# Will this change to a Trainium2 kernel pass its check?

The kernel runs 3 model parts in a row (pe, gru, lumina) on the 8 cores of one Trainium2 chip. It is written with Tile and Bass and kept as a source tree under src/, which a build step joins into one file. The check builds it, runs it in the instruction-level simulator with the race detector on, and compares the outputs with a reference. The source before the change passes.

## The change

~~~diff
--- a/src/common/banks.py
+++ b/src/common/banks.py
@@ -11,7 +11,7 @@
     ("score", (3, 4, 5), "att", "att", ("max_first",)),
     ("out", (6, 7), "att", "att", ()),
     ("own", (1, 2), "att", "att", ("max", "max_first")),
-    ("mod", (0,), "att", "att", ("max",)),
+    ("mod", (5,), "att", "att", ("score",)),
     ("wo", (0, 1, 2, 3), "wo", "wo", ()),
     ("norm_b", (0, 1), "wo", "wo", ("wo",)),
     ("wo_b", (6,), "wo", "wo", ()),
--- a/src/pe/layer.py
+++ b/src/pe/layer.py
@@ -46,19 +46,13 @@
     projected.late[1] = load_behind_projections
     def after_maxes():
         own.append(output.Own(k, loads.own, s.wide.read[s.wide.count - 1]))
-        def column(j):
-            k.pe.after(*s.narrow.read[s.narrow.count - 1])
-            k.mod = mod.columns(k, silu, (j,))
-        calls = [*(lambda j=j: column(j) for j in range(9)), lambda: own.append(mod.keep(k, k.mod))]
-        for i, call in enumerate(own[0].calls()):
-            calls.insert(2 * i, call)
-        return calls
+        return own[0].calls()
     attention.run(k, projected, s, after_maxes)
-    own, read = own
-    k.pe.after(k.dve, read)
+    k.mod = mod.columns(k, silu, range(9))
+    read = mod.keep(k, k.mod)
     k.x.arrived(k.sp, "mix2")
     k.stream.each(down_tail, 4, 1, [(k.pe, k.mod)])
-    h2 = output.run(k, own.mark, lambda count: warm(k, banks.of("warm_wo"), count))
+    h2 = output.run(k, own[0].mark, lambda count: warm(k, banks.of("warm_wo"), count))
     tables.use(k, tables.GELU)
     mod.send(k, read, h2)
     act, x2_mark = mlp.up(k, h2)
~~~

## Review

The diff moves the mod columns from the after_maxes calls, where they stood between and after the own-block calls, to after attention.run, and changes the PSUM bank row for mod from bank 0 to bank 5 with score as its guard. How does src/common/banks.py turn such a row into banks, and what do the last fields of a row mean?

~~~text
$ cat -n src/common/banks.py | sed -n '1,80p'
1	from src.common.stages import STAGES
2	ROWS = (
3	    ("tile", (0, 1), "start", "qkv", ()),
4	    ("q", (2,), "start", "qkv", ()),
5	    ("k", (3,), "start", "qkv", ()),
6	    ("pair", (4, 5), "start", "qkv", ()),
7	    ("v", (6,), "start", "qkv", ()),
8	    ("spare", (7,), "start", "qkv", ()),
9	    ("max", (0, 1, 2), "att", "att", ()),
10	    ("max_first", (1, 2, 3, 4), "att", "att", ("max",)),
11	    ("score", (3, 4, 5), "att", "att", ("max_first",)),
12	    ("out", (6, 7), "att", "att", ()),
13	    ("own", (1, 2), "att", "att", ("max", "max_first")),
14	    ("mod", (0,), "att", "att", ("max",)),
15	    ("wo", (0, 1, 2, 3), "wo", "wo", ()),
16	    ("norm_b", (0, 1), "wo", "wo", ("wo",)),
17	    ("wo_b", (6,), "wo", "wo", ()),
18	    ("norm", (4, 5), "wo", "wo", ()),
19	    ("warm_wo", (3,), "wo", "wo", ("wo",)),
20	    ("up", (0, 1, 2, 3, 6, 7, 4, 5), "up", "up", ()),
21	    ("down", (0, 1, 2, 3), "down", "down", ()),
22	    ("rows0", (4, 7), "gru_out", "gru_out", ()),
23	    ("gate_rx", (0, 1), "gru", "gru", ()),
24	    ("gate_z", (2, 3), "gru", "gru", ()),
25	    ("gate_h", (4,), "gru", "gru", ()),
26	    ("state", (5, 6), "down", "gru", ()),
27	    ("warm_gru", (7,), "gru", "gru", ()),
28	    ("shift", (7, 3), "gru", "gru", ("gate_z", "warm_gru")),
29	    ("angles", (1,), "gru", "gru", ("gate_rx",)),
30	    ("late", (1, 3), "gru", "gru_out", ("gate_rx", "gate_z", "shift", "angles")),
31	    ("norm_x", (0, 2), "gru_out", "l_in", ()),
32	    ("rows1_late", (5,), "gru_out", "l_in", ()),
33	    ("down_last", (5,), "l_in", "l_in", ("rows1_late",)),
34	    ("warm_in", (3,), "l_in", "l_in", ()),
35	    ("pack", (0, 1, 2), "l_qkv", "l_qkv", ()),
36	    ("mean", (3, 4), "l_qkv", "l_qkv", ()),
37	    ("rows0_last", (5,), "l_qkv", "l_qkv", ()),
38	    ("l_v", (6, 7), "l_qkv", "l_qkv", ()),
39	    ("l_score", (0, 1, 2), "l_att", "l_att", ()),
40	    ("l_max", (3, 4, 5), "l_att", "l_att", ()),
41	    ("l_out", (3, 4, 5), "l_att", "l_att", ("l_max",)),
42	    ("l_row", (6, 7), "l_att", "l_att", ()),
43	    ("warm_att", (7,), "l_att", "l_att", ("l_row",)),
44	    ("early", (7,), "l_att", "l_att", ("l_row", "warm_att")),
45	    ("part", (0, 1, 2, 6), "l_wo", "l_wo", ()),
46	    ("sum", (7, 0), "l_wo", "l_wo", ("part",)),
47	    ("rows1_early", (2,), "l_wo", "l_wo", ("part",)),
48	    ("l_norm", (3, 4), "l_wo", "l_wo", ()),
49	    ("warm_wo2", (5,), "l_wo", "l_wo", ()),
50	    ("gate", (0, 2), "l_ff", "l_ff", ()),
51	    ("gated", (1, 6), "l_ff", "l_ff", ()),
52	    ("part2", (3, 4, 5, 7), "l_down", "l_down", ()),
53	    ("sum2", (0, 6), "l_down", "l_down", ()),
54	    ("rows2", (1, 2), "l_down", "l_down", ()),
55	)
56	def checked(rows):
57	    stage, table = STAGES.index, {}
58	    for i, (name, banks, first, last, _) in enumerate(rows):
59	        for other, others, a, b, _ in rows[:i]:
60	            meet = stage(first) <= stage(b) and stage(a) <= stage(last) and set(banks) & set(others)
61	            assert not meet or other in rows[i][4], (other, name)
62	        table[name] = banks
63	    return table
64	TABLE = checked(ROWS)
65	def of(name):
66	    banks = TABLE[name]
67	    return banks[0] if len(banks) == 1 else banks
~~~

The rows are checked by stage and banks: a shared bank in overlapping stages needs only the earlier name in the last field, so mod on 5 with score listed builds this table; norm holds 4 and 5 in the next stage, wo. From the diff's second hunk: in src/pe/layer.py, what runs before and after attention.run and which waits stand there?

~~~text
$ cat -n src/pe/layer.py | sed -n '1,80p'
1	from src.common import banks, consts, tables, vectors
2	from src.common.lines import Batch
3	from src.common.warm import warm
4	from src.gru import layer as gru_layer
5	from src.lumina import layer as lumina_layer
6	from src.lumina import load as lumina_load
7	from src.lumina import mod
8	from src.pe import attention, first, load, mlp, output, project
9	from src.pe.config import TILES
10	class Loads:
11	    def __init__(self, k):
12	        tc = k.tc
13	        self.early, self.late, self.consts, self.qkv = (Batch(tc, n) for n in ("early", "late", "consts", "qkv"))
14	        self.angles, self.own = Batch(tc, "angles"), Batch(tc, "own")
15	        self.x = [Batch(tc, f"x{t}") for t in range(TILES)]
16	def start(k):
17	    loads = Loads(k)
18	    load.x_and_weights(k, loads.x, loads.qkv)
19	    consts.load(k, loads.consts)
20	    tables.use(k, tables.GATES)
21	    vectors.load_early(k, loads.early)
22	    load.angles(k, loads.angles)
23	    vectors.load_late(k, loads.late)
24	    return loads
25	def run(k):
26	    nc, sb = k.nc, k.sb
27	    loads = start(k)
28	    loads.x[TILES - 1].done(k.sp)
29	    up, (down, down_tail, down_last) = load.up_weights(k), load.down_weights(k)
30	    for key, out, in_ in (*load.output_weights(k), *up[:6]):
31	        k.stream.push(key, out, in_)
32	    projected, s = first.run(k, loads)
33	    k.pe.after(k.act, projected.tables)
34	    k.cols = vectors.turn(k, loads.late, project.BANK_SPARE)
35	    silu = mod.condition(k, (k.pool, k.cols))
36	    own = []
37	    def load_behind_projections():
38	        k.sp.after(k.pe, projected.last)
39	        k.sp.after(k.pe, projected.turns[2, 0].turned)
40	        k.sp.after(k.dve, projected.turns[2, 0].raw)
41	        k.pool.after(k.dve, projected.turns[2, 0].raw)
42	        k.sp.after(k.pool, k.pool.mark(nc.gpsimd.memset(sb.pe_xo[:, 1], 0.0)))
43	        load.own_rows(k, loads.own)
44	        for key, out, in_ in (*lumina_load.mod_weights(k), *up[6:], *down, *down_last):
45	            k.stream.push(key, out, in_)
46	    projected.late[1] = load_behind_projections
47	    def after_maxes():
48	        own.append(output.Own(k, loads.own, s.wide.read[s.wide.count - 1]))
49	        def column(j):
50	            k.pe.after(*s.narrow.read[s.narrow.count - 1])
51	            k.mod = mod.columns(k, silu, (j,))
52	        calls = [*(lambda j=j: column(j) for j in range(9)), lambda: own.append(mod.keep(k, k.mod))]
53	        for i, call in enumerate(own[0].calls()):
54	            calls.insert(2 * i, call)
55	        return calls
56	    attention.run(k, projected, s, after_maxes)
57	    own, read = own
58	    k.pe.after(k.dve, read)
59	    k.x.arrived(k.sp, "mix2")
60	    k.stream.each(down_tail, 4, 1, [(k.pe, k.mod)])
61	    h2 = output.run(k, own.mark, lambda count: warm(k, banks.of("warm_wo"), count))
62	    tables.use(k, tables.GELU)
63	    mod.send(k, read, h2)
64	    act, x2_mark = mlp.up(k, h2)
65	    tables.use(k, tables.GATES)
66	    for line in (k.act, k.dve):
67	        k.x.departed(line, k.x.sent)
68	    gru_layer.prefetch(k, lumina_load.projection_weights(k))
69	    lumina_layer.prefetch_early(k)
70	    k.gains = mod.gains(k)
71	    entry = gru_layer.Entry(k, gru_layer.small_loads(k, [(k.pe, k.wo_done)]))
72	    angles = lumina_layer.Angles(k)
73	    y = mlp.down(k, act, x2_mark, entry.chunk)
74	    return y, lambda: mlp.last_product(k), entry, angles
~~~

The old column(j) called k.pe.after on the last s.narrow.read before each mod product, and PE waited on the DVE keep before output.run; the change drops both. Hazards opened: mod against the last score readers in bank 5, norm (4, 5) against keep, the weights' release through k.mod, and ordering of sends. Where are mod, score, norm and their banks used in src/?

~~~text
$ grep -rnE 'banks\.of\("?(mod|score|norm|max|max_first|wo|own|out|norm_b|wo_b|warm_wo)"?\)|def (columns|keep|send|condition|gains)\b|k\.mod\b|mod\.keep' src
src/pe/layer.py:51:            k.mod = mod.columns(k, silu, (j,))
src/pe/layer.py:52:        calls = [*(lambda j=j: column(j) for j in range(9)), lambda: own.append(mod.keep(k, k.mod))]
src/pe/layer.py:60:    k.stream.each(down_tail, 4, 1, [(k.pe, k.mod)])
src/pe/layer.py:61:    h2 = output.run(k, own.mark, lambda count: warm(k, banks.of("warm_wo"), count))
src/pe/attention.py:5:BANKS_NARROW, BANKS_WIDE, BANKS_FIRST = banks.of("max")[:1], banks.of("max")[1:2], banks.of("max_first")[::2]
src/pe/attention.py:6:BANKS_SCORE, BANKS_OUT, BANKS_EARLY = banks.of("score"), banks.of("out"), banks.of("tile")
src/gru/layer.py:42:    def keep(self):
src/gru/state.py:6:def columns(matrix, parity, groups=slice(0, GROUPS)):
src/gru/state.py:45:def keep(k, g, s):
src/common/results.py:7:    def send(self, k, at, n, src, *ready):
src/common/exchange.py:6:    def send(self, key, dst, src, behind=None, **pattern):
src/lumina/reduce.py:12:def send(k, key, spreads, behind):
src/lumina/mod.py:4:BANK = banks.of("mod")
src/lumina/mod.py:8:def condition(k, cols):
src/lumina/mod.py:25:def columns(k, silu, blocks):
src/lumina/mod.py:29:def keep(k, mark):
src/lumina/mod.py:32:def send(k, read, past):
src/lumina/mod.py:36:def gains(k):
~~~

src/lumina/mod.py line 4 takes the bank, and columns, keep and send are at its lines 25 to 32; attention takes narrow from the first max bank and score from its three. In src/lumina/mod.py, which tile do columns and keep use, on which engines, and does columns wait on anything before writing the bank?

~~~text
$ cat -n src/lumina/mod.py | sed -n '1,50p'
1	from src.common import banks, vectors
2	from src.common.names import ACT, P
3	from src.lumina.config import GAIN_A, GAIN_M, KC, SHIFT_A
4	BANK = banks.of("mod")
5	def vector(k, which, c=0, count=1):
6	    at = KC * which + c
7	    return k.sb.l_mod[:, :, :].rearrange("p r j -> p (r j)")[:, at : at + count]
8	def condition(k, cols):
9	    nc, sb = k.nc, k.sb
10	    cond = vectors.col(k, "lumina_cond", 0, KC)
11	    k.act.after(*cols)
12	    k.pool.after(*cols)
13	    k.pool.after(k.act, k.act.mark(nc.scalar.activation(out=sb.l_th[:, :], in_=cond, func=ACT.Tanh, scale=0.5)))
14	    k.pool.chain(nc.gpsimd.tensor_mul(sb.l_c0[:, :], sb.l_th[:, :], cond))
15	    k.pool.chain(nc.gpsimd.tensor_add(sb.l_c0[:, :], sb.l_c0[:, :], cond))
16	    return k.pool.mark(nc.gpsimd.tensor_scalar_mul(sb.l_silu[:, :], sb.l_c0[:, :], 0.5))
17	def chunk(k, j, silu):
18	    nc, sb = k.nc, k.sb
19	    k.pe.after(k.pool, silu)
20	    for i in range(3):
21	        k.stream.wait(k.pe, f"l_mod{i}")
22	    for c in range(KC):
23	        inst = nc.tensor.matmul(sb.bank(BANK)[:, j : j + 1], lhsT=sb.l_w_mod[:, c, j * P : (j + 1) * P], rhs=sb.l_silu[:, c : c + 1], start=(c == 0), stop=(c == KC - 1))
24	    return inst
25	def columns(k, silu, blocks):
26	    for j in blocks:
27	        inst = chunk(k, j, silu)
28	    return k.pe.mark(inst)
29	def keep(k, mark):
30	    k.dve.after(k.pe, mark)
31	    return k.dve.mark(k.nc.vector.tensor_add(k.sb.l_modown[:, :], k.sb.bank(BANK)[:, 0:9], vectors.col(k, "lumina_b_mod", 0, 9)))
32	def send(k, read, past):
33	    for line, m in (*past, (k.dve, read)):
34	        k.pool.after(line, m)
35	    k.x.gather("mod", k.sb.l_mod[:, :, :], k.sb.l_modown[:, :])
36	def gains(k):
37	    nc, sb = k.nc, k.sb
38	    k.x.arrived(k.dve, "mod")
39	    nc.vector.tensor_copy(sb.l_sh[:, :], vector(k, SHIFT_A, 0, KC))
40	    nc.vector.tensor_scalar_add(sb.l_g1[:, :], vector(k, GAIN_A, 0, KC), 1.0)
41	    return k.dve.mark(nc.vector.tensor_scalar_add(sb.l_g2[:, :], vector(k, GAIN_M, 0, KC), 1.0))
~~~

The same grep pointed to src/pe/attention.py lines 5 and 6 for the score, out, narrow and wide banks. In src/pe/attention.py, where may PE wait for the readers of the score tiles?

~~~text
$ cat -n src/pe/attention.py | sed -n '1,80p'
1	from src.common import banks, softmax, tables
2	from src.common.names import AXIS, P
3	from src.pe.config import CHUNKS, SCALE, TILES
4	PIECES = ((0, 512), (512, 768))
5	BANKS_NARROW, BANKS_WIDE, BANKS_FIRST = banks.of("max")[:1], banks.of("max")[1:2], banks.of("max_first")[::2]
6	BANKS_SCORE, BANKS_OUT, BANKS_EARLY = banks.of("score"), banks.of("out"), banks.of("tile")
7	JOBS = [(j, h) for j in range(len(CHUNKS)) for h in range(2)]
8	WAIT, SPARE = 2, 11
9	EARLY = 2
10	LATER = (1, 3)
11	class State:
12	    def __init__(self, k):
13	        self.narrow, self.wide, self.wide_first = (softmax.Pass(slots) for slots in (BANKS_NARROW, BANKS_WIDE, BANKS_FIRST))
14	        self.score_ring, self.early_ring = softmax.Pass(BANKS_SCORE), softmax.Pass(BANKS_EARLY)
15	        self.rows, self.scored, self.weighed, self.inverse, self.divided = {}, {}, {}, {}, {}
16	        self.first, self.maxes, row = [], [], None
17	        for i, job in enumerate(JOBS):
18	            first, second, finish = max_units(k, self, job, i < EARLY)
19	            self.first += first if i < EARLY else []
20	            units = second if i < EARLY else [unit for pair in zip(first, second) for unit in pair]
21	            self.maxes += [*units[:2], *([row] if row else []), *units[2:]]
22	            row = finish
23	        self.maxes += [lambda: None, row]
24	    def early(self, k, count):
25	        for _ in range(count):
26	            self.first.pop(0)()
27	def max_units(k, s, job, early):
28	    sb, nc = k.sb, k.nc
29	    j, h = job
30	    _, _, t0, n, _, _ = CHUNKS[j]
31	    tiles = n // P
32	    m, marks = sb.pe_m1[:, h, 0:tiles], []
33	    def unit(t, i):
34	        k0, width = PIECES[i]
35	        ring = ((s.early_ring if early else s.narrow), (s.wide if s.score_ring.count else s.wide_first))[i]
36	        softmax.max_unit(k, ring, sb.pe_qa[:, h, t0 + t * P : t0 + (t + 1) * P], sb.pe_ka[:, h], k0, width, sb.pe_m2[:, h, t, i : i + 1])
37	        if (t, i) == (tiles - 1, 1):
38	            k.dve.after(*ring.read[ring.count - 1])
39	            marks.append(k.dve.mark(nc.vector.reduce_max(out=m, in_=sb.pe_m2[:, h, 0:tiles], axis=AXIS.X)))
40	    def finish():
41	        s.rows[job] = k.act, softmax.max_rows(k, m, marks[0], tiles, s.narrow, sb.pe_qa[64:65, h, t0 : t0 + n], k.act)
42	    return [lambda t=t: unit(t, 0) for t in range(tiles)], [lambda t=t: unit(t, 1) for t in range(tiles)], finish
43	def units_of(job):
44	    tiles = 512 // CHUNKS[job[0]][3]
45	    return [(job, t, tiles) for t in range(0, TILES, tiles)]
46	def score(k, s, job, t, tiles):
47	    sb, (j, h) = k.sb, job
48	    _, _, t0, n, _, _ = CHUNKS[j]
49	    probs = (sb.pe_PT0, sb.pe_PT1)[h]
50	    if t == 0:
51	        k.pe.after(*s.rows[job])
52	    free = (k.pe, s.weighed.get((j - 1, h, t + tiles - 1)))
53	    keys = [sb.pe_ka[:, h, u * P : (u + 1) * P] for u in range(t, t + tiles)]
54	    s.scored[job, t] = softmax.score_unit(k, s.score_ring, sb.pe_qa[:, h, t0 : t0 + n], keys, n, SCALE, probs[:, t : t + tiles, 0:n], free)
55	def value(k, s, job, t, tiles):
56	    sb, (j, h) = k.sb, job
57	    n = CHUNKS[j][3]
58	    probs = (sb.pe_PT0, sb.pe_PT1)[h]
59	    if t == 0:
60	        k.pe.after(k.dve, s.divided.get((j - 1, h)))
61	    for u in range(t, t + tiles):
62	        s.weighed[j, h, u] = softmax.value_unit(k, sb.bank(BANKS_OUT[h])[:, 0:n], sb.pe_va[:, u, h * P : h * P + P], probs[:, u, 0:n], s.scored[job, t], u == 0, u == TILES - 1)
63	def invert(k, s, job):
64	    sb, (j, h) = k.sb, job
65	    n = CHUNKS[j][3]
66	    mine, sums = softmax.halves(h == 1)
67	    k.act.after(k.pe, s.weighed[j, h, TILES - 1])
68	    k.act.after(k.dve, s.divided.get((j - 1, h)))
69	    k.act.chain(softmax.log(k, sb.pe_ln[mine, 0:n], sb.bank(BANKS_OUT[h])[sums, 0:n]))
70	    s.inverse[job] = k.act.mark(softmax.inverse(k, sb.pe_rl[mine, 0:n], sb.pe_ln[mine, 0:n]))
71	def divide(k, s, job):
72	    sb, (j, h) = k.sb, job
73	    _, _, _, n, each, own = CHUNKS[j]
74	    mine = softmax.halves(h == 1)[0]
75	    src = sb.bank(BANKS_OUT[h])[mine, 0:n].rearrange("p (c w) -> p c w", w=each)
76	    rec = sb.pe_rl[mine, 0:n].rearrange("p (c w) -> p c w", w=each)
77	    k.dve.after(k.act, s.inverse[job])
78	    s.divided[job] = k.dve.mark(k.nc.vector.tensor_mul(sb.pe_mix[mine, :, own : own + each], src, rec))
79	    if h == 1:
80	        k.pool.after(k.dve, s.divided[job])
~~~

mod.columns adds no wait for bank 5 beyond silu and the l_mod stream; value passes s.scored to softmax.value_unit, so the closing wait may lie in it. The names score_unit and value_unit point to src/common/softmax.py. Which engine reads a score bank, and does value_unit make PE wait for that reader?

~~~text
$ cat -n src/common/softmax.py | sed -n '1,60p'
1	from src.common.names import ACT, AXIS, P
2	class Pass:
3	    def __init__(self, banks):
4	        self.banks, self.count, self.written, self.read = banks, 0, {}, {}
5	    def take(self, k):
6	        u = self.count
7	        self.count += 1
8	        if u >= len(self.banks):
9	            k.pe.after(*self.read[u - len(self.banks)])
10	        return u, self.banks[u % len(self.banks)]
11	def max_unit(k, ring, q, keys, k0, n, out):
12	    nc = k.nc
13	    u, bank = ring.take(k)
14	    ps = k.sb.bank(bank, -(-n // 512))
15	    for at in range(0, n, 512):
16	        m = min(512, n - at)
17	        inst = nc.tensor.matmul(ps[:, at : at + m], lhsT=q, rhs=keys[:, k0 + at : k0 + at + m], start=True, stop=True)
18	    ring.written[u] = k.pe.mark(inst)
19	    k.dve.after(k.pe, ring.written[u])
20	    ring.read[u] = (k.dve, k.dve.mark(nc.vector.reduce_max(out=out, in_=ps[:, 0:n], axis=AXIS.X)))
21	def max_rows(k, m, mark, count, ring, q_row, copier):
22	    nc = k.nc
23	    u, bank = ring.take(k)
24	    ps = k.sb.bank(bank)[64:65, 0 : count * P]
25	    k.pe.after(k.dve, mark)
26	    for i in range(count):
27	        inst = nc.tensor.matmul(ps[:, i * P : (i + 1) * P], lhsT=m[:, i : i + 1], rhs=k.sb.k_minus[:, :], start=True, stop=True)
28	    ring.written[u] = k.pe.mark(inst)
29	    copier.after(k.pe, ring.written[u])
30	    copy = nc.scalar.copy if copier is k.act else nc.vector.tensor_copy
31	    ring.read[u] = (copier, copier.mark(copy(q_row, ps)))
32	    return ring.read[u][1]
33	def score_unit(k, ring, q, keys, n, scale, probs, probs_free):
34	    nc = k.nc
35	    u, bank = ring.take(k)
36	    ps = k.sb.bank(bank)[:, 0 : len(keys) * n].rearrange("p (t n) -> p t n", n=n)
37	    for t, tile in enumerate(keys):
38	        inst = nc.tensor.matmul(ps[:, t], lhsT=tile, rhs=q, start=True, stop=True)
39	    ring.written[u] = k.pe.mark(inst)
40	    k.act.after(k.pe, ring.written[u])
41	    k.act.after(*probs_free)
42	    ring.read[u] = (k.act, k.act.mark(nc.scalar.activation(out=probs, in_=ps, func=ACT.Exp, scale=scale)))
43	    return ring.read[u][1]
44	def value_unit(k, out, values, probs, probs_mark, first, last):
45	    k.pe.after(k.act, probs_mark)
46	    return k.pe.mark(k.nc.tensor.matmul(out, lhsT=values, rhs=probs, start=first, stop=last))
47	def halves(odd):
48	    return (slice(64, 128), slice(0, 64)) if odd else (slice(0, 64), slice(64, 128))
49	def log(k, out, sums):
50	    return k.nc.scalar.activation(out=out, in_=sums, func=ACT.Ln)
51	def inverse(k, out, logs):
52	    return k.nc.scalar.activation(out=out, in_=logs, func=ACT.Exp, scale=-1.0)
~~~

attention.py stopped at line 80, before run. In src/pe/attention.py from line 80, in what order does run issue scores, values, the after_maxes calls and invert, and are any values left for after it returns?

~~~text
$ cat -n src/pe/attention.py | sed -n '79,140p'
79	    if h == 1:
80	        k.pool.after(k.dve, s.divided[job])
81	        k.x.scatter(f"mix{j}", sb.pe_mixall[:, :, own : own + each], sb.pe_mix[:, :, own : own + each])
82	def begin(k, p, n):
83	    for which in range(2):
84	        p.turns[0, which].hold(k.pe)
85	    k.pe.after(k.pool, p.blank)
86	    k.pe.after(k.act, n.copied[TILES - 1])
87	    return State(k)
88	def run(k, p, s, after_maxes):
89	    for i in (1, 2):
90	        p.turns[i, 1].hold(k.pe)
91	    for which in range(2):
92	        k.pe.after(k.act, p.raw[2, which])
93	    k.pe.after(*s.early_ring.read[s.early_ring.count - 1])
94	    tables.use(k, tables.ATTENTION)
95	    maxes = s.maxes
96	    units = [unit for job in JOBS for unit in units_of(job)]
97	    later, last = {}, []
98	    for call in p.beside:
99	        maxes.pop(0)()
100	        call()
101	    k.pe.after(*s.wide_first.read[s.wide_first.count - 1])
102	    beside = len(maxes)
103	    for i in range(len(units) + 2 + LATER[-1]):
104	        if i < len(units):
105	            score(k, s, *units[i])
106	        if i in p.late:
107	            p.late[i]()
108	        while maxes and len(maxes) > beside - (i + 1 - WAIT) * beside / (len(units) - SPARE - WAIT):
109	            maxes.pop(0)()
110	            if not maxes:
111	                last = after_maxes()
112	        if last:
113	            last.pop(0)()
114	        if 2 <= i < len(units) + 2:
115	            job, t, tiles = units[i - 2]
116	            k.pe.after(k.dve, p.values[2])
117	            value(k, s, job, t, tiles)
118	            if t + tiles == TILES:
119	                later[i + LATER[0]] = lambda job=job: invert(k, s, job)
120	                later[i + LATER[1]] = lambda job=job: divide(k, s, job)
121	        if i in later:
122	            later[i]()
123	    return s
~~~

layer.py line 61 calls output.run after the dropped PE wait on the DVE keep, with own.mark. In src/pe/output.py, which waits stand on PE before the writes to the wo and norm banks, and what does Own.calls use of banks 1 and 2?

~~~text
$ cat -n src/pe/output.py | sed -n '1,80p'
1	from src.common import banks, consts, norm, vectors
2	from src.common.names import ALU, P
3	from src.pe.config import EPS, KC, OWN, WIDTH
4	BANKS, BANK_B, BANKS_OWN, BANKS_NORM, BANKS_NORM_B = (banks.of(name) for name in ("wo", "wo_b", "own", "norm", "norm_b"))
5	A, B = slice(0, P), slice(P, OWN)
6	class Own:
7	    def __init__(self, k, batch, free):
8	        self.k = k
9	        batch.done(k.pe)
10	        k.pe.after(*free)
11	    def calls(self):
12	        return [lambda i=i: self.quarter(i) for i in range(4)]
13	    def quarter(self, i):
14	        k, nc, sb, half = self.k, self.k.nc, self.k.sb, i // 2
15	        ps = sb.bank_bf(BANKS_OWN[half])[:, 0 : 4 * OWN].rearrange("p (k t) -> p k t", k=4)
16	        for c in (2 * i, 2 * i + 1):
17	            nc.tensor.transpose(ps[:, c % 4, 0:P], sb.pe_xo[:, 0, c * P : (c + 1) * P], sb.k_ident[:, :])
18	            inst = nc.tensor.transpose(ps[:, c % 4, P:OWN], sb.pe_xo[:, 1, c * P : (c + 1) * P], sb.k_ident[:, 0:32])
19	        if i % 2:
20	            k.dve.after(k.pe, k.pe.mark(inst))
21	            k.dve.after(k.pool, k.cols)
22	            rows = slice(4 * half, 4 * half + 4)
23	            bias = sb.v_bols[:, rows].unsqueeze(2).broadcast_to([P, 4, OWN])
24	            self.mark = k.dve.mark(nc.vector.tensor_tensor(out=sb.pe_x2e[:, rows], in0=ps, in1=bias, op=ALU.add))
25	def first_tokens(k, x_mark):
26	    nc, sb = k.nc, k.sb
27	    for j in range(2):
28	        k.x.arrived(k.pe, f"mix{j}")
29	    for i in range(2):
30	        k.stream.wait(k.pe, f"w_o{i}")
31	    k.pe.after(k.dve, x_mark)
32	    k.dve.after(k.dve, x_mark)
33	    read, parts = {}, []
34	    for m in range(KC):
35	        ps = sb.bank(BANKS[m % 4])[:, 0:P]
36	        k.pe.after(k.dve, read.get(m - 4))
37	        for r in range(KC):
38	            inst = nc.tensor.matmul(ps, lhsT=sb.w_o[:, r, m * P : (m + 1) * P], rhs=sb.pe_mixall[:, r, A], start=(r == 0), stop=(r == KC - 1))
39	        k.dve.after(k.pe, k.pe.mark(inst))
40	        x = sb.pe_x2e[:, m, A]
41	        read[m] = k.dve.mark(nc.vector.scalar_tensor_tensor(out=x, in0=ps, scalar=vectors.col(k, "pe_ls_a", m), in1=x, op0=ALU.mult, op1=ALU.add))
42	        k.act.after(k.dve, read[m])
43	        parts.append((sb.pe_x2b[:, m, A], k.act, k.act.mark(nc.scalar.copy(sb.pe_x2b[:, m, A], x))))
44	    return read[KC - 1], parts
45	def last_tokens(k):
46	    nc, sb = k.nc, k.sb
47	    k.x.arrived(k.pe, "mix2")
48	    n = OWN - P
49	    ps = sb.bank(BANK_B)[:, 0 : KC * n].rearrange("p (m t) -> p m t", t=n)
50	    for m in range(KC):
51	        for r in range(KC):
52	            w = sb.w_o[:, r, m * P : (m + 1) * P]
53	            inst = nc.tensor.matmul(ps[:, m], lhsT=w, rhs=sb.pe_mixall[:, r, B], start=m + r == 0, stop=r == KC - 1, skip_group_check=True)
54	    k.wo_done = k.pe.mark(inst)
55	    k.dve.after(k.pe, k.wo_done)
56	    x, t, scale = sb.pe_x2e[:, :, B], sb.pe_cb[:, :, :], vectors.col(k, "pe_ls_a", 0, KC).unsqueeze(2).broadcast_to([P, KC, n])
57	    k.dve.chain(nc.vector.tensor_mul(t, ps, scale))
58	    mark = k.dve.mark(nc.vector.tensor_add(x, t, x))
59	    k.act.after(k.dve, mark)
60	    return mark, (k.act, k.act.mark(nc.scalar.copy(sb.pe_x2b[:, :, B], x)))
61	def run(k, x_mark, warm):
62	    sb, eps = k.sb, consts.eps(k, EPS)
63	    mark, parts = first_tokens(k, x_mark)
64	    (last_mark, rounded), ready = last_tokens(k), []
65	    first = norm.feature_norm(
66	        k, sb.pe_x2e[:, :, A], mark, parts, sb.pe_c[:, :, :], sb.pe_sq[:, :, A], sb.pe_rstd[:, 1, A], sb.pe_rstd[:, 0, A], KC, P, WIDTH,
67	        eps, BANKS_NORM, sb.pe_h2[:, :, A], lambda i: vectors.col(k, "pe_g_m", i), lambda i: vectors.col(k, "pe_b_m", i),
68	    )
69	    next(first)
70	    last = norm.short_norm(
71	        k, last_mark, sb.pe_x2e[:, :, B], sb.pe_x2b[:, :, B], rounded, sb.pe_cb[:, :, :], sb.pe_sq[:, :, B], sb.pe_rstd[:, 1, B], sb.pe_rstd[:, 0, B], KC, OWN - P,
72	        WIDTH, eps, BANKS_NORM_B, sb.pe_h2[:, :, B], vectors.col(k, "pe_g_m", 0, KC), vectors.col(k, "pe_b_m", 0, KC), (slice(0, KC),), lambda i, m: ready.append((k.dve, m)),
73	    )
74	    next(last)
75	    next(first)
76	    warm(3)
77	    next(last)
78	    warm(5)
79	    marks = norm.finish(first)
80	    norm.finish(last)
~~~

The last value waits on the last exp of score, and first_tokens waits on DVE reads of m-4, issued after keep; norm is still open. Bank 0's last narrow reader is s.rows, awaited by score at t 0. Still open: the SBUF life of mod's operands, now read later. Where are l_w_mod, l_silu, l_modown placed and guarded in src/, and where are bank, after, mark and each defined?

~~~text
$ grep -rnE 'l_w_mod|l_silu|l_modown|l_c0|l_th\b|def (bank|bank_bf|after|mark|chain|each|mod_weights|down_weights|up_weights|feature_norm|short_norm)\b|l_mod\b' src
src/pe/load.py:23:def up_weights(k):
src/pe/load.py:26:def down_weights(k):
src/common/norm.py:25:def feature_norm(k, x, x_mark, parts, c, sq, ln, rstd, chunks, n, width, eps, banks, out, gain, bias):
src/common/norm.py:53:def short_norm(k, x_mark, x, xb, ready, c, sq, ln, rstd, chunks, n, width, eps, banks, out, gain, bias, parts, follow):
src/common/arena.py:31:    def bank(self, first, count=1):
src/common/arena.py:33:    def bank_bf(self, first, count=1):
src/common/lines.py:7:    def mark(self, inst):
src/common/lines.py:11:    def chain(self, inst):
src/common/lines.py:15:    def after(self, line, value):
src/common/stream.py:21:    def each(self, loads, most, chunks, free=()):
src/lumina/plan.py:9:    ("l_w_mod", W_DN + 32768, (P, 12, 1152), BF, "att", "wo"),
src/lumina/plan.py:13:    ("l_silu", 3264, (P, 12), BF, "start", "wo"),
src/lumina/plan.py:14:    ("l_modown", 3296, (P, 9), F32, "start", "gru"),
src/lumina/plan.py:15:    ("l_mod", 3360, (P, 8, 9), F32, "start", "end"),
src/lumina/plan.py:18:    ("l_th", 3776, (P, 12), F32, "start", "gru"),
src/lumina/plan.py:19:    ("l_c0", 3872, (P, 12), F32, "start", "gru"),
src/lumina/plan.py:71:MIDDLE_USE = ("k_mats", "k_eps", "g_yT", "g_y1", "l_mod", "l_g2", "l_recv", "l_x2", "l_xT", "l_x2b", "l_c", "l_sq2", "l_rstd", "l_h2", "l_h2all")
src/lumina/plan.py:73:    "k_mats", "l_mod", "l_recv", "l_x2", "l_h2all", "l_w_gate", "l_w_up", "l_w_down", "l_sg", "l_hid", "l_send", "l_c2", "l_y", "l_yn",
src/lumina/mod.py:7:    return k.sb.l_mod[:, :, :].rearrange("p r j -> p (r j)")[:, at : at + count]
src/lumina/mod.py:13:    k.pool.after(k.act, k.act.mark(nc.scalar.activation(out=sb.l_th[:, :], in_=cond, func=ACT.Tanh, scale=0.5)))
src/lumina/mod.py:14:    k.pool.chain(nc.gpsimd.tensor_mul(sb.l_c0[:, :], sb.l_th[:, :], cond))
src/lumina/mod.py:15:    k.pool.chain(nc.gpsimd.tensor_add(sb.l_c0[:, :], sb.l_c0[:, :], cond))
src/lumina/mod.py:16:    return k.pool.mark(nc.gpsimd.tensor_scalar_mul(sb.l_silu[:, :], sb.l_c0[:, :], 0.5))
src/lumina/mod.py:21:        k.stream.wait(k.pe, f"l_mod{i}")
src/lumina/mod.py:23:        inst = nc.tensor.matmul(sb.bank(BANK)[:, j : j + 1], lhsT=sb.l_w_mod[:, c, j * P : (j + 1) * P], rhs=sb.l_silu[:, c : c + 1], start=(c == 0), stop=(c == KC - 1))
src/lumina/mod.py:31:    return k.dve.mark(k.nc.vector.tensor_add(k.sb.l_modown[:, :], k.sb.bank(BANK)[:, 0:9], vectors.col(k, "lumina_b_mod", 0, 9)))
src/lumina/mod.py:35:    k.x.gather("mod", k.sb.l_mod[:, :, :], k.sb.l_modown[:, :])
src/lumina/load.py:11:def mod_weights(k):
src/lumina/load.py:13:    return [(f"l_mod{i}", k.sb.l_w_mod[:, 4 * i : 4 * i + 4], src[:, 4 * i : 4 * i + 4]) for i in range(3)]
~~~

The plan keeps l_w_mod from att to wo, l_silu to wo, l_modown to gru; l_w_mod starts 32768 past W_DN. The grep pointed to src/common/norm.py line 25 for feature_norm, which takes BANKS_NORM in output.run. Which PE waits precede its first write to bank 5, and can the dropped wait on keep matter there?

~~~text
$ cat -n src/common/norm.py | sed -n '1,60p'
1	from src.common.names import ACT, ALU, P
2	def affine(k, line, out, x, scale, shift):
3	    if line is k.act:
4	        return line.mark(k.nc.scalar.activation(out=out, in_=x, func=ACT.Identity, scale=scale, bias=shift))
5	    return line.mark(k.nc.vector.tensor_scalar(out=out, in0=x, scalar1=scale, scalar2=shift, op0=ALU.mult, op1=ALU.add))
6	def sums(k, parts, bank, n):
7	    ps = k.sb.bank(bank)[:, 0:n]
8	    for i, (part, line, mark) in enumerate(parts):
9	        k.pe.after(line, mark)
10	        inst = k.nc.tensor.matmul(ps, lhsT=k.sb.k_ones[:, :], rhs=part, start=(i == 0), stop=(i == len(parts) - 1))
11	    return k.pe.mark(inst)
12	def root(k, bank, n, mark, width, eps, ln, rstd):
13	    nc = k.nc
14	    k.act.after(k.pe, mark)
15	    m = k.act.mark(nc.scalar.activation(out=ln, in_=k.sb.bank(bank)[:, 0:n], func=ACT.Ln, scale=1.0 / width, bias=eps))
16	    k.act.after(k.act, m)
17	    m = k.act.mark(nc.scalar.activation(out=rstd, in_=ln, func=ACT.Exp, scale=-0.5))
18	    return m
19	def finish(steps):
20	    while True:
21	        try:
22	            next(steps)
23	        except StopIteration as end:
24	            return end.value
25	def feature_norm(k, x, x_mark, parts, c, sq, ln, rstd, chunks, n, width, eps, banks, out, gain, bias):
26	    nc, sb = k.nc, k.sb
27	    total = sums(k, parts, banks[0], n)
28	    mean = sb.bank(banks[0])[:, 0:n].unsqueeze(1).broadcast_to([P, chunks, n])
29	    k.dve.after(k.pe, total)
30	    k.dve.after(k.dve, x_mark)
31	    half, squares, centred = chunks // 2, [], {}
32	    for a, b in ((0, half), (half, chunks)):
33	        centred[a] = k.dve.mark(
34	            nc.vector.scalar_tensor_tensor(out=c[:, a:b], in0=mean[:, a:b], scalar=-1.0 / width, in1=x[:, a:b], op0=ALU.mult, op1=ALU.add)
35	        )
36	        k.act.after(k.dve, centred[a])
37	        m = k.act.mark(nc.scalar.activation(out=sq[:, a:b], in_=c[:, a:b], func=ACT.Square))
38	        squares += [(sq[:, i], k.act, m) for i in range(a, b)]
39	    yield
40	    total = sums(k, squares, banks[1], n)
41	    m = root(k, banks[1], n, total, width, eps, ln, rstd)
42	    yield
43	    k.dve.after(k.act, m)
44	    k.dve.after(k.dve, centred[half])
45	    scaled = [k.dve.mark(nc.vector.tensor_mul(c[:, a:b], c[:, a:b], rstd.unsqueeze(1).broadcast_to([P, half, n]))) for a, b in ((0, half), (half, chunks))]
46	    marks = []
47	    for line, rows in ((k.act, range(half + 1)), (k.dve, range(half + 1, chunks))):
48	        for i in rows:
49	            line.after(k.dve, scaled[i // half])
50	            last = affine(k, line, out[:, i], c[:, i], gain(i), bias(i))
51	        marks.append((line, last))
52	    return marks
53	def short_norm(k, x_mark, x, xb, ready, c, sq, ln, rstd, chunks, n, width, eps, banks, out, gain, bias, parts, follow):
54	    nc, sb = k.nc, k.sb
55	    wide = lambda column: column.unsqueeze(2).broadcast_to([P, column.shape[1], n])
56	    row = lambda ap, count=chunks: ap.unsqueeze(1).broadcast_to([P, count, n])
57	    total = sums(k, [(xb[:, i], *ready) for i in range(chunks)], banks[0], n)
58	    k.dve.after(k.pe, total)
59	    k.dve.after(k.dve, x_mark)
60	    centred = k.dve.chain(nc.vector.scalar_tensor_tensor(out=c, in0=row(sb.bank(banks[0])[:, 0:n]), scalar=-1.0 / width, in1=x, op0=ALU.mult, op1=ALU.add))
~~~

The closing of the keep hazard by a later DVE mark rests on what a mark is; the grep pointed to src/common/lines.py lines 7 to 15. Does a wait on a later mark of an engine also cover that engine's earlier marks, and does anything there get cleared?

~~~text
$ cat -n src/common/lines.py | sed -n '1,60p'
1	class Line:
2	    def __init__(self, tc, engine, name):
3	        self.e, self.name = engine, name
4	        self.sem = tc.alloc_semaphore(f"line_{name}")
5	        self.n = 0
6	        self.seen = {}
7	    def mark(self, inst):
8	        inst.then_inc(self.sem, 1)
9	        self.n += 1
10	        return self.n
11	    def chain(self, inst):
12	        value = self.mark(inst)
13	        self.after(self, value)
14	        return value
15	    def after(self, line, value):
16	        if value and self.seen.get(line.name, 0) < value:
17	            self.e.wait_ge(line.sem, value)
18	            self.seen[line.name] = value
19	class Batch:
20	    def __init__(self, tc, name):
21	        self.name, self.sem, self.n = name, tc.alloc_semaphore(f"batch_{name}"), 0
22	    def load(self, engine, out, in_):
23	        engine.dma_start(out=out, in_=in_).then_inc(self.sem, 16)
24	        self.n += 16
25	        return self
26	    def done(self, line):
27	        if line.seen.get(self.name, 0) < self.n:
28	            line.e.wait_ge(self.sem, self.n)
29	            line.seen[self.name] = self.n
~~~

Still open is the l_mod weight wait, now further along PE, and down_tail's release through k.mod; the grep pointed to src/common/stream.py line 21 for each. In src/common/stream.py, which queue and semaphores carry the loads, and can the later PE wait meet other increments or block?

~~~text
$ cat -n src/common/stream.py | sed -n '1,60p'
1	LANES = 6
2	class Stream:
3	    def __init__(self, tc, sp):
4	        self.sp = sp
5	        self.sems = [tc.alloc_semaphore(f"stream_{i}") for i in range(LANES)]
6	        self.count = 0
7	        self.at = {}
8	    def push(self, key, out, in_, free=(), most=LANES):
9	        i, lane = self.count, self.count % LANES
10	        if i >= most:
11	            self.arrived(self.sp, i - most)
12	        for line, mark in free:
13	            self.sp.after(line, mark)
14	        self.sp.e.dma_start(out=out, in_=in_).then_inc(self.sems[lane], 16)
15	        self.at[key] = i
16	        self.count += 1
17	    def pieces(self, key, parts, free=(), most=LANES):
18	        for i, (out, in_) in enumerate(parts):
19	            self.push((key, i), out, in_, free, most)
20	        self.at[key] = self.count - 1, len(parts)
21	    def each(self, loads, most, chunks, free=()):
22	        for key, out, in_ in loads:
23	            parts = [(out[:, i : i + chunks], in_[:, i : i + chunks]) for i in range(0, out.shape[1], chunks)]
24	            self.pieces(key, parts, free, most)
25	    def wait(self, line, key):
26	        last, count = self.at[key] if isinstance(self.at[key], tuple) else (self.at[key], 1)
27	        for i in range(max(last - count + 1, last - LANES + 1), last + 1):
28	            self.arrived(line, i)
29	    def arrived(self, line, i):
30	        lane, value = i % LANES, 16 * (i // LANES + 1)
31	        name = f"stream_{lane}"
32	        if line.seen.get(name, 0) < value:
33	            line.e.wait_ge(self.sems[lane], value)
34	            line.seen[name] = value
~~~

norm.py showed squares waiting on ACT, which waits on DVE centred before bank 5 is written; lines.py showed counting semaphores with one increment per mark and no clear in the lines read; stream.py showed monotonic lane counts, with push making the SP wait for load i - most once i reaches most. Bank 5 is closed on both sides; l_w_mod's neighbours were not all read. Does the check agree that the kernel passes?

## Verdict

1. The change moves the nine mod products and keep after attention.run, puts them in bank 5, and drops two PE waits: on the last narrow read and on keep. 2. Bank 5, score then mod: score_unit's reader is ACT (softmax.py 42). value_unit makes PE wait for that mark (line 45), and the loop of attention.py 103 runs past the last value (114-117). PE has therefore waited for the last exp before mod. Closed. 3. Bank 5, mod then norm: feature_norm writes banks[1] only after squares; sums waits on their ACT marks (norm.py 9), ACT waits on DVE centred (36), issued after keep. One increment per mark (lines.py 7-10) makes that count include keep. Closed. 4. Bank 0 for wo: mod has left it. Its last narrow reader is the ACT copy of max_rows, and score waits on s.rows at t == 0 (attention.py 51); earlier readers are awaited by ring.take. Closed. 5. Own: four calls now drain, quarters 1 and 3 set mark, and first_tokens waits on it (output.py 31). Closed. 6. Weights: l_mod is pushed at late[1], before mod; down_tail still waits on k.mod, so no cycle was seen, and stream.py lane counts only rise. Closed on those lines. 7. SBUF: plan.py keeps l_w_mod and l_silu through wo, l_modown to gru; send waits on keep. The other residents of these ranges were not read, so this stays open, with a likely harmless outcome. The heaviest risk, bank 5, comes out ordered.

Forecast: passes.

## The check

~~~text
tile_stack_pe_gru_lumina.py: 47 modules, 2184 lines
Relative error of output 0 in the simulator: 2.944e-03
Relative error of output 1 in the simulator: 4.073e-03
Relative error of output 2 in the simulator: 4.555e-03
1 passed
~~~

## What the pass rests on

The check passed, so the open SBUF question did not bite in that run; the pass does not show which order carries it. The weightiest is mod standing behind the last value on PE, since bank 5 has no wait of its own in mod.columns. If the same products are issued directly after the last score, ahead of the last values, does the race detector report bank 5?

The mod products carry no wait for bank 5. They are safe because they stand behind the last value, where value_unit (softmax.py 45) makes PE wait for the last ACT exp. Issued right after the last score, PE has waited through the exp of the fourth unit from the end, by value and by score_ring.take. The last three scores fill the three score banks, so one exp reading bank 5 is not ordered with the mod products writing columns 0 to 8. The detector should raise RaceCondition.

~~~diff
--- a/src/pe/attention.py
+++ b/src/pe/attention.py
@@ -85,7 +85,7 @@
     k.pe.after(k.pool, p.blank)
     k.pe.after(k.act, n.copied[TILES - 1])
     return State(k)
-def run(k, p, s, after_maxes):
+def run(k, p, s, after_maxes, columns):
     for i in (1, 2):
         p.turns[i, 1].hold(k.pe)
     for which in range(2):
@@ -103,6 +103,8 @@
     for i in range(len(units) + 2 + LATER[-1]):
         if i < len(units):
             score(k, s, *units[i])
+            if i == len(units) - 1:
+                k.mod = columns()
         if i in p.late:
             p.late[i]()
         while maxes and len(maxes) > beside - (i + 1 - WAIT) * beside / (len(units) - SPARE - WAIT):
--- a/src/pe/layer.py
+++ b/src/pe/layer.py
@@ -47,8 +47,7 @@
     def after_maxes():
         own.append(output.Own(k, loads.own, s.wide.read[s.wide.count - 1]))
         return own[0].calls()
-    attention.run(k, projected, s, after_maxes)
-    k.mod = mod.columns(k, silu, range(9))
+    attention.run(k, projected, s, after_maxes, lambda: mod.columns(k, silu, range(9)))
     read = mod.keep(k, k.mod)
     k.x.arrived(k.sp, "mix2")
     k.stream.each(down_tail, 4, 1, [(k.pe, k.mod)])
~~~

The build likely succeeds, and the simulator should stop with a RaceCondition between a mod matmul of PE writing PSUM bank 5 and an ACT exp reading a score there.

~~~text
tile_stack_pe_gru_lumina.py: 47 modules, 2185 lines
E   concourse.bass_interp.WorkerRaceCondition: Worker process crashed during simulation: 1 (exit code 1), 2 (exit code 1), 3 (exit code 1), 4 (exit code 1), 5 (exit code 1), 6 (exit code 1), 7 (exit code 1), 8 (exit code 1)
E   Worker 1 raised bass_rust.PsumBankConflict: PSUM bank conflict (core 0): PE WRITE(psum_banks) and the earlier Activation READ(psum_banks) both use PSUM bank 5, partitions 0-31, and nothing orders them: the earlier instruction is Activation instruction #99 and engine PE is only synchronized with Activation instructions through #98. Two engines may not access one 2048-byte PSUM bank within the same 32-partition quadrant at the same time, reads included and whether or not their bytes overlap (here partitions 0-127 on Activation and 0-127 on PE): the bank is one single-ported RAM per partition and the hardware does not arbitrate. On trn2 the NEFF runs to completion and NRT reports TRAINIUM_NC_ERROR_TYPE_PSUM_COLLISION (NRT_EXEC_COMPLETED_WITH_ERR, code 1004), a colliding read can return corrupted data and a colliding Activation or DVE write is mostly dropped; measured for every pairing of a PE write, an Activation read or write and a DVE read or write in one block, clean across quadrants and across banks. Order the two with a semaphore wait, or put them on different banks. (neuron-cc
E   Prior Instruction I-1439 : ACT Activation wait:S[line_pe]>=179 out=[dt.bfloat16@timed_kernel/pe_PT1_140_set+2048:[[5120, 128], [512, 2], [1, 256]]] in=[dt.float32@psum_banks_set+2560:[[4096, 128], [1, 512]], 0, 0.125, 0] func=ActivationFunctionType.Exp  update:S[line_act]++1 layer=timed_kernel
E   Current Instruction I-1463 :  PE Matmult wait:S[stream_4]>=32 out=[dt.float32@psum_banks_set+2560:[[4096, 128], [1, 1]]] in=[dt.bfloat16@timed_kernel/l_silu_183_set:[[12, 128], [1, 1]], dt.bfloat16@timed_kernel/l_w_mod_179_set:[[13824, 128], [1, 128]]] start_tensor_calc=True stop_tensor_calc=False tile_size=(128, 128) tile_position=(0, 0)  layer=timed_kernel
E   Prior READ AP: PhysicalAccessPattern(ap=[[4096, 128], [1, 512]], offset=2560, dtype=dt.float32, dynamic_ap_info=None, memref='psum_banks', memsetref='psum_banks_set', shape_register=None, bass_ap=None)
E   Current WRITE AP: PhysicalAccessPattern(ap=[[4096, 128], [1, 1]], offset=2560, dtype=dt.float32, dynamic_ap_info=None, memref='psum_banks', memsetref='psum_banks_set', shape_register=None, bass_ap=None)
E   Prior Instruction Traceback:
E     File "test_sim_stack_pe_gru_lumina.py", line 1161, in test_tile_stack_pe_gru_lumina
E       _rtest()
E     File "test_sim_stack_pe_gru_lumina.py", line 867, in test_tile_stack_pe_gru_lumina
E       _ret = tile_stack_pe_gru_lumina_kernel(tc, ins, outs)
E     File "src/main.py:36, in tile_stack_pe_gru_lumina_kernel
E       schedule__run(k)
E     File "src/schedule.py:15, in schedule__run
E       schedule__stages(k)
E     File "src/schedule.py:21, in schedule__stages
E       y, last_product, entry, angles = pe_layer__run(k)
E     File "src/pe/layer.py:50, in pe_layer__run
E       pe_attention__run(k, projected, s, after_maxes, lambda: lumina_mod__columns(k, silu, range(9)))
E     File "src/pe/attention.py:105, in pe_attention__run
E       pe_attention__score(k, s, *units[i])
E     File "src/pe/attention.py:54, in pe_attention__score
E       s.scored[job, t] = common_softmax__score_unit(k, s.score_ring, sb.pe_qa[:, h, t0 : t0 + n], keys, n, pe_config__SCALE, probs[:, t : t + tiles, 0:n], free)
E     File "src/common/softmax.py:42, in common_softmax__score_unit
E       ring.read[u] = (k.act, k.act.mark(nc.scalar.activation(out=probs, in_=ps, func=common_names__ACT.Exp, scale=scale)))
E   Current Instruction Traceback:
E     File "test_sim_stack_pe_gru_lumina.py", line 1161, in test_tile_stack_pe_gru_lumina
E       _rtest()
E     File "test_sim_stack_pe_gru_lumina.py", line 867, in test_tile_stack_pe_gru_lumina
E       _ret = tile_stack_pe_gru_lumina_kernel(tc, ins, outs)
E     File "src/main.py:36, in tile_stack_pe_gru_lumina_kernel
E       schedule__run(k)
E     File "src/schedule.py:15, in schedule__run
E       schedule__stages(k)
E     File "src/schedule.py:21, in schedule__stages
E       y, last_product, entry, angles = pe_layer__run(k)
E     File "src/pe/layer.py:50, in pe_layer__run
E       pe_attention__run(k, projected, s, after_maxes, lambda: lumina_mod__columns(k, silu, range(9)))
E     File "src/pe/attention.py:107, in pe_attention__run
E       k.mod = columns()
...
E       inst = lumina_mod__chunk(k, j, silu)
E     File "src/lumina/mod.py:23, in lumina_mod__chunk
E       inst = nc.tensor.matmul(sb.bank(lumina_mod__BANK)[:, j : j + 1], lhsT=sb.l_w_mod[:, c, j * common_names__P : (j + 1) * common_names__P], rhs=sb.l_silu[:, c : c + 1], start=(c == 0), stop=(c == lumina_config__KC - 1))
E   (The other workers' errors are in this exception's `raised`, and on stderr.)
1 failed
~~~

## Why

In src/pe/layer.py mod.columns follows attention.run, so on PE its bank 5 products stand behind the last values. For these, value_unit (src/common/softmax.py, line 45) makes PE wait on line_act for the score exps, the one that reads bank 5 last among them. With the products issued directly after the last score, ahead of the last values, worker 1 raised PsumBankConflict on bank 5: PE was synchronized through Activation #98, and the exp reading the bank was #99. That supports the order; the runs do not isolate the line 45 wait.

In these runs mod's products held where PE had already waited for the last earlier read of the bank they write, and failed where its waits stopped one Activation instruction before that read.

Read before the verdict: src/common/banks.py:1-80, src/pe/layer.py:1-80, src/lumina/mod.py:1-50, src/pe/attention.py:1-80, src/common/softmax.py:1-60, src/pe/attention.py:79-140, src/pe/output.py:1-80, src/common/norm.py:1-60, src/common/lines.py:1-60, src/common/stream.py:1-60.
